# Will this change to a Trainium2 kernel pass its check?

The kernel runs 3 model parts in a row (gptneo, yuan, nllbd) on the 8 cores of one Trainium2 chip. It is written with Tile and Bass and kept as a source tree under src/, which a build step joins into one file. The check builds it, runs it in the instruction-level simulator with the race detector on, and compares the outputs with a reference. The source before the change passes.

## The change

~~~diff
--- a/src/schedule.py
+++ b/src/schedule.py
@@ -53,11 +53,11 @@
         qt, new = rope.run(k, qk)
         k.pool.wait(projected)
         memory.clear(k)
-        kept = []
+        emptied, kept = [], []
         for c in range(CHUNKS):
             if c + AHEAD < CHUNKS:
                 turned.append(keys.turn_chunk(k, c + AHEAD, landed[c + AHEAD], free))
-            scored = scores.chunk(k, c, turned[c][0], qt, kept)
+            scored = scores.chunk(k, c, turned[c][0], qt, emptied, kept)
         landed = [y_loads.cache(k, "v", c, (turned[c][1],)) for c in range(CHUNKS)]
         n_loads.memory(k, (projected, scored))
         normed, diag = soften.rows(k, kept[-1], new)
--- a/src/yuan/keys.py
+++ b/src/yuan/keys.py
@@ -1,5 +1,5 @@
 from src.common import evac, turn
-from src.yuan.config import BLOCKS, KEY_BANKS
+from src.yuan.config import BLOCKS, EARLY, KEY_BANKS
 EMPTIES = "DADAD"
 PER_BANK = 8
 def turn_chunk(k, c, landed, free):
@@ -14,6 +14,8 @@
         at = c * BLOCKS + j * PER_BANK
         free[bank] = evac.copy(k, lane, kt[:, at:at + PER_BANK, :].rearrange("p b s -> p (b s)"), k.half(bank), read)
         points.append(free[bank])
+        if c == EARLY and j == 0:
+            k.ends(read, "y_kt")
     k.ends(read, f"y_kv{c}")
     return points, read
 
--- a/src/yuan/plan.py
+++ b/src/yuan/plan.py
@@ -11,7 +11,7 @@
                ("y_rot", [128, 4, 2, 64], BF), ("y_qt", [128, 128, 2], BF), ("y_dg", [128, 2, 128], BF), ("y_pe", [128, RUN, 2, SPAN], F32),
                ("y_mt0", [128, 128], BF), ("y_mt1", [128, 128], BF), ("y_vnew", [128, 2, 128], BF), ("y_ys0", [64, 256], BF), ("y_ys1", [64, 256], BF))
     arena.plan("work", 0, ("y_high", [128, RUN, GROUPS, PACK], BF), ("y_low", [128, RUN, GROUPS, PACK], BF))
-    arena.plan("work", 8 * KB, ("y_own", [128, BLOCKS, PACK, 2], F32), ("y_sum", [128, BLOCKS, PACK], F32))
+    arena.plan("work", 8 * KB, ("y_own0", [128, BLOCKS, PACK, 2], F32), ("y_own1", [128, BLOCKS, PACK, 2], F32), ("y_sum", [128, BLOCKS, PACK], F32))
     arena.plan("work", 6 * KB, ("y_sq1", [128, 1024], BF), ("y_sq2", [128, 1024], BF))
     arena.plan("fixed", 7 * KB - 64, ("y_stat", [128, 16], F32))
     arena.plan("mail", 8 * KB, ("mix0", [128, 8, 128], BF), ("mix1", [128, 8, 128], BF), ("y1", [128, 8, 256], BF))
--- a/src/yuan/scores.py
+++ b/src/yuan/scores.py
@@ -1,25 +1,25 @@
 from src.common.kinds import OP
 from src.yuan.config import BLOCKS, PACK, PER_CHUNK, RUN, SCORE_BANKS
-def chunk(k, c, keys, queries, kept):
-    nc, dve, kt, qt = k.nc, k.dve, k.sb("y_kt"), k.sb("y_qt")
+def chunk(k, c, keys, queries, emptied, kept):
+    nc, dve, pool, kt, qt = k.nc, k.dve, k.pool, k.sb("y_kt"), k.sb("y_qt")
     out = k.bank(SCORE_BANKS[c % 2])[:, 0:BLOCKS * RUN].rearrange("p (n q) -> p n q", q=RUN)
-    k.pe.wait(queries, *keys, *kept[c - 2:c - 1] if c > 1 else ())
+    k.pe.wait(queries, *keys, *emptied[c - 2:c - 1] if c > 1 else ())
     for j in range(BLOCKS):
         group = c * PER_CHUNK + j // RUN
         m = nc.tensor.matmul(out=out[:, j, :], lhsT=kt[:, c * BLOCKS + j, :], rhs=qt[:, group * PACK:group * PACK + PACK, :].rearrange("e b h -> e (b h)"),
                              start=j == 0, stop=j == BLOCKS - 1, skip_group_check=True)
     p = k.pe.mark(m)
-    if c == 0:
-        k.ends(p, "y_kt")
-    own = k.sb("y_own")
-    dve.wait(p, *kept[-1:])
+    own = k.sb(f"y_own{c % 2}")
+    dve.wait(p, *kept[c - 2:c - 1] if c > 1 else ())
     mine = k.sb("blocks")[:].unsqueeze(1).broadcast_to([128, BLOCKS, RUN])
-    dve.wait(dve.mark(nc.vector.tensor_tensor(out=own[:].rearrange("p n b h -> p n (b h)"), in0=out, in1=mine, op=OP.mult)))
+    emptied.append(dve.mark(nc.vector.tensor_tensor(out=own[:].rearrange("p n b h -> p n (b h)"), in0=out, in1=mine, op=OP.mult)))
+    pool.wait(emptied[-1])
     score = k.sb("y_sum")
-    dve.wait(dve.mark(nc.vector.tensor_tensor(out=score[:], in0=own[:, :, :, 0], in1=own[:, :, :, 1], op=OP.add)))
+    pool.wait(*kept[-1:])
+    pool.wait(pool.mark(nc.gpsimd.tensor_tensor(out=score[:], in0=own[:, :, :, 0], in1=own[:, :, :, 1], op=OP.add)))
     score = score[:].rearrange("p (n a) b -> p n a b", a=RUN)
     high, low = (k.sb(n)[:, :, c * PER_CHUNK:c * PER_CHUNK + PER_CHUNK, :].rearrange("p a n b -> p n a b") for n in ("y_high", "y_low"))
-    dve.wait(dve.mark(nc.vector.tensor_copy(out=high, in_=score)))
-    kept.append(dve.mark(nc.vector.tensor_tensor(out=low, in0=score, in1=high, op=OP.subtract)))
+    pool.wait(pool.mark(nc.gpsimd.tensor_copy(out=high, in_=score)))
+    kept.append(pool.mark(nc.gpsimd.tensor_tensor(out=low, in0=score, in1=high, op=OP.subtract)))
     return p
 
~~~

## Review

The diff changes src/schedule.py around line 53, where memory.clear(k) stands just before the loop over CHUNKS whose scores now run partly on the Pool engine. What stands ahead on Pool there, and what runs after the loop?

~~~text
$ cat -n src/schedule.py | sed -n '1,80p'
1	from src.common import consts, vectors, warm
2	from src.common.exchange import Exchange
3	from src.common.kernel import Kernel
4	from src.gptneo import down, loads as g_loads, norm as g_norm, plan as g_plan, reduce, up
5	from src.gptneo.config import TURN_BANKS
6	from src.nllbd.config import CQ_BANK, UP_BANKS, WARM_BANK
7	from src.nllbd import cross, finish, loads as n_loads, memory, mlp, plan as n_plan, residual, rows, self_in, self_mix
8	from src.yuan import keys, loads as y_loads, norm as y_norm, out, plan as y_plan, project, rope, scores, soften, values
9	from src.yuan.config import AHEAD, CHUNKS, EARLY
10	def shards(cols, rows, vec):
11	    heads = (None, cols[1], None, None)
12	    return {**g_loads.shards(cols, rows, vec), **y_loads.shards(cols, heads), **n_loads.shards(cols, rows, vec)}
13	def run(tc, ins, outs, stack):
14	    k = Kernel(tc, ins, outs, stack)
15	    nc = tc.nc
16	    consts.place(k.arena)
17	    vectors.place(k.arena)
18	    g_plan.place(k.arena)
19	    y_plan.place(k.arena)
20	    n_plan.place(k.arena)
21	    x = Exchange(k, stack, ["parts0", "y0", "mix0", "mix1", "y1", "mixa", "mixc", "parts1", "y2"], 10)
22	    with k.stage("gptneo"):
23	        landed = g_loads.inputs(k)
24	        ups, downs = g_loads.weights(k)
25	        small = vectors.load_early(k)
26	        ident = consts.make(k)
27	        late = vectors.load_late(k)
28	        k.table("exp")
29	        spread = vectors.spread_early(k, small, ident, TURN_BANKS[1])
30	        h = g_norm.run(k, landed, spread, ident)
31	        k.table("gelu")
32	        hid, up_read = up.run(k, h, ups)
33	        key_loads = [y_loads.cache(k, "k", c, (up_read,)) for c in range(EARLY)]
34	        y_loads.weights(k)
35	        k.table("exp")
36	        vectors.spread_late(k, late, TURN_BANKS[0])
37	        down.run(k, hid, downs)
38	    x.swap_rows(k.arena.peek("parts0")[:], k.arena.peek("g_part")[:])
39	    free, turned = {}, []
40	    with k.stage("yuan_keys"):
41	        landed = key_loads + [y_loads.cache(k, "k", c, ()) for c in range(EARLY, CHUNKS)]
42	        y_loads.out_weights(k)
43	        for c in range(EARLY):
44	            turned.append(keys.turn_chunk(k, c, landed[c], free))
45	    with k.stage("gptneo_sum"):
46	        reduce.run(k)
47	    x.gather_rows(k.arena.peek("y0")[:], k.arena.peek("g_ys")[:])
48	    with k.stage("yuan"):
49	        for c in range(EARLY, AHEAD):
50	            turned.append(keys.turn_chunk(k, c, landed[c], free))
51	        tiles, root = y_norm.run(k)
52	        qk, v, projected = project.run(k, tiles, root)
53	        qt, new = rope.run(k, qk)
54	        k.pool.wait(projected)
55	        memory.clear(k)
56	        kept = []
57	        for c in range(CHUNKS):
58	            if c + AHEAD < CHUNKS:
59	                turned.append(keys.turn_chunk(k, c + AHEAD, landed[c + AHEAD], free))
60	            scored = scores.chunk(k, c, turned[c][0], qt, kept)
61	        landed = [y_loads.cache(k, "v", c, (turned[c][1],)) for c in range(CHUNKS)]
62	        n_loads.memory(k, (projected, scored))
63	        normed, diag = soften.rows(k, kept[-1], new)
64	        weights = soften.columns(k, normed)
65	        values.begin(k, v, diag)
66	        for c in range(4):
67	            mixed = values.chunk(k, c, landed[c], weights)
68	        values.finish(k, 0, mixed)
69	    x.gather(k.arena.peek("mix0")[:], k.arena.peek("y_mt0")[:])
70	    with k.stage("yuan_late"):
71	        for c in range(4, CHUNKS):
72	            mixed = values.chunk(k, c, landed[c], weights)
73	        values.finish(k, 1, mixed)
74	    x.gather(k.arena.peek("mix1")[:], k.arena.peek("y_mt1")[:])
75	    with k.stage("yuan_out_early"):
76	        out.run(k, 0)
77	    x.gather(k.arena.peek("y1")[0:64], k.arena.peek("y_ys0")[:])
78	    with k.stage("yuan_out"):
79	        memory_turned = memory.turned(k)
80	        out.run(k, 1)
~~~

The lines show k.pool.wait(projected) and memory.clear(k) ahead of the loop, turn_chunk at three places in two stages and soften.rows after the loop; Pool's own queue is not fully shown. The diff moves k.ends for y_kt and splits y_own: where are ends, stage and the tiles y_kt, y_own, y_sum, y_high, y_low defined or read?

~~~text
$ grep -rnE 'def (ends|stage|sb|half|bank|wait|mark|peek|plan)\b|y_own|y_sum|y_high|y_low|y_kt|EARLY\b|AHEAD|SCORE_BANKS|KEY_BANKS|CHUNKS =|BLOCKS, |RUN =|PACK =' src
src/schedule.py:9:from src.yuan.config import AHEAD, CHUNKS, EARLY
src/schedule.py:33:        key_loads = [y_loads.cache(k, "k", c, (up_read,)) for c in range(EARLY)]
src/schedule.py:41:        landed = key_loads + [y_loads.cache(k, "k", c, ()) for c in range(EARLY, CHUNKS)]
src/schedule.py:43:        for c in range(EARLY):
src/schedule.py:49:        for c in range(EARLY, AHEAD):
src/schedule.py:58:            if c + AHEAD < CHUNKS:
src/schedule.py:59:                turned.append(keys.turn_chunk(k, c + AHEAD, landed[c + AHEAD], free))
src/common/arena.py:21:    def plan(self, region, at, *rows):
src/common/arena.py:30:    def peek(self, name):
src/common/lane.py:12:    def mark(self, instruction):
src/common/lane.py:16:    def wait(self, *points):
src/common/vectors.py:6:EARLY = ("gptneo_g_m", "gptneo_b_m", "gptneo_b_up")
src/common/vectors.py:21:    return k.stream.group("early", k.nc.scalar, _loads(k, EARLY))
src/common/vectors.py:24:    loads = _loads(k, [v for v in (*GAINS, *BIASES) if v not in EARLY])
src/common/kernel.py:21:    def ends(self, point, *names):
src/common/kernel.py:32:    def stage(self, name):
src/yuan/config.py:2:CHUNKS = 8
src/yuan/config.py:3:RUN = 8
src/yuan/config.py:4:PACK = RUN // 2
src/yuan/config.py:9:EARLY, AHEAD = 2, 4
src/yuan/config.py:11:KEY_BANKS = (0, 1, 2, 3)
src/yuan/config.py:14:SCORE_BANKS = (4, 5)
src/yuan/values.py:2:from src.yuan.config import BLOCKS, CHUNKS, MIX_BANKS, PACK, PER_CHUNK, RUN
src/yuan/values.py:4:def bank(k, half):
src/yuan/plan.py:2:from src.yuan.config import BLOCKS, CHUNKS, GROUPS, PACK, RUN, SPAN
src/yuan/plan.py:5:    arena.plan("flow", 0, *((f"y_kv{c}", [128, BLOCKS, 128], BF) for c in range(CHUNKS)))
src/yuan/plan.py:6:    arena.plan("keys", 0, ("y_kt", [128, CHUNKS * BLOCKS, 128], BF))
src/yuan/plan.py:13:    arena.plan("work", 0, ("y_high", [128, RUN, GROUPS, PACK], BF), ("y_low", [128, RUN, GROUPS, PACK], BF))
src/yuan/plan.py:14:    arena.plan("work", 8 * KB, ("y_own", [128, BLOCKS, PACK, 2], F32), ("y_sum", [128, BLOCKS, PACK], F32))
src/yuan/soften.py:11:        for n in ("y_high", "y_low"):
src/yuan/soften.py:13:                                 start=a == 0 and n == "y_high", stop=a == RUN - 1 and n == "y_low", skip_group_check=True)
src/yuan/scores.py:2:from src.yuan.config import BLOCKS, PACK, PER_CHUNK, RUN, SCORE_BANKS
src/yuan/scores.py:4:    nc, dve, kt, qt = k.nc, k.dve, k.sb("y_kt"), k.sb("y_qt")
src/yuan/scores.py:5:    out = k.bank(SCORE_BANKS[c % 2])[:, 0:BLOCKS * RUN].rearrange("p (n q) -> p n q", q=RUN)
src/yuan/scores.py:13:        k.ends(p, "y_kt")
src/yuan/scores.py:14:    own = k.sb("y_own")
src/yuan/scores.py:16:    mine = k.sb("blocks")[:].unsqueeze(1).broadcast_to([128, BLOCKS, RUN])
src/yuan/scores.py:18:    score = k.sb("y_sum")
src/yuan/scores.py:21:    high, low = (k.sb(n)[:, :, c * PER_CHUNK:c * PER_CHUNK + PER_CHUNK, :].rearrange("p a n b -> p n a b") for n in ("y_high", "y_low"))
src/yuan/keys.py:2:from src.yuan.config import BLOCKS, KEY_BANKS
(43 lines in all)
~~~

The grep showed def ends and def stage in src/common/kernel.py at lines 21 and 32, EARLY as 2 and AHEAD as 4, and y_kt as one tile of region keys. Does ends only record a release point?

~~~text
$ cat -n src/common/kernel.py | sed -n '1,75p'
1	from contextlib import contextmanager
2	from src.common.arena import Arena
3	from src.common.banks import Banks
4	from src.common.lane import Lane
5	from src.common.stream import Stream
6	class Kernel:
7	    def __init__(self, tc, ins, outs, stack):
8	        nc = tc.nc
9	        self.tc, self.nc, self.ins, self.outs = tc, nc, ins, outs
10	        self.arena, self.banks = Arena(nc, stack), Banks(nc)
11	        self.sb, self.bank, self.half = self.arena.__getitem__, self.banks.floats, self.banks.halves
12	        self.pe, self.act = Lane(tc, "pe", nc.tensor), Lane(tc, "act", nc.scalar)
13	        self.dve, self.pool = Lane(tc, "dve", nc.vector), Lane(tc, "pool", nc.gpsimd)
14	        self.sp = Lane(tc, "sp", nc.sync)
15	        self.lanes = [self.pe, self.act, self.dve, self.pool, self.sp]
16	        self.section, self.done = 0, None
17	        self.stream = Stream(self)
18	        self.tables = {"exp": "natural_log_exp_and_others", "gelu": "gelu_apprx_tanh_and_others"}
19	    def lists(self, point, *tensors):
20	        self.done.setdefault((point.sem, point.value), []).extend(t[:] for t in tensors)
21	    def ends(self, point, *names):
22	        self.named.update(names)
23	        self.lists(point, *(self.arena.peek(n) for n in names))
24	    def set_apart(self):
25	        if (self.dve.sem, self.dve.count) in self.done:
26	            self.dve.mark(self.nc.vector.memset(self.sb("pad")[:, 0:1], 0.0))
27	        if (self.act.sem, self.act.count) in self.done:
28	            self.act.mark(self.nc.scalar.copy(out=self.sb("pad")[:, 1:2], in_=self.sb("eps")[:, 0:1]))
29	    def table(self, which):
30	        self.nc.scalar.preload_act_table_set(self.tables[which])
31	    @contextmanager
32	    def stage(self, name):
33	        self.section += 1
34	        self.done, self.named = {}, set()
35	        for lane in self.lanes:
36	            lane.restart(self.section)
37	        self.stream.restart()
38	        self.arena.used.clear()
39	        self.banks.used.clear()
40	        with self.tc.tile_critical(name=name, done=self.done):
41	            yield
42	            self.set_apart()
43	            last = [(lane.sem, lane.count) for lane in self.lanes if lane.count]
44	            used = [self.arena.peek(n) for n in sorted(self.arena.used - self.named)] + [self.banks.banks[i] for i in sorted(self.banks.used)]
45	            for key in last:
46	                self.done.setdefault(key, []).extend(t[:] for t in used)
~~~

Lines 19-23 and 43-46 of src/common/kernel.py show that ends records one release point and removes the name from the stage's final release list; whether Tile uses it for entry was not shown. The diff also adds a tile to the row planned in region work at 8 KB: which tiles lie at those offsets in src/yuan/plan.py, and with what shapes?

~~~text
$ cat -n src/yuan/plan.py | sed -n '1,25p'
1	from src.common.kinds import BF, F32
2	from src.yuan.config import BLOCKS, CHUNKS, GROUPS, PACK, RUN, SPAN
3	KB = 1024
4	def place(arena):
5	    arena.plan("flow", 0, *((f"y_kv{c}", [128, BLOCKS, 128], BF) for c in range(CHUNKS)))
6	    arena.plan("keys", 0, ("y_kt", [128, CHUNKS * BLOCKS, 128], BF))
7	    arena.plan("keys", 44 * KB, ("y_pn", [128, RUN, PACK, 2, SPAN], BF))
8	    arena.plan("near", 0, *((f"y_w{n}", [128, 16, 256], BF) for n in "qkvo"))
9	    arena.plan("near", 16 * KB, ("y_blk", [128, PACK, 2, RUN, GROUPS], BF))
10	    arena.plan("work", 0, ("y_h", [128, 16, 128], BF), ("y_qk", [128, 4, 2, 64], F32), ("y_t1", [128, 4, 2, 64], F32), ("y_t2", [128, 4, 2, 64], F32),
11	               ("y_rot", [128, 4, 2, 64], BF), ("y_qt", [128, 128, 2], BF), ("y_dg", [128, 2, 128], BF), ("y_pe", [128, RUN, 2, SPAN], F32),
12	               ("y_mt0", [128, 128], BF), ("y_mt1", [128, 128], BF), ("y_vnew", [128, 2, 128], BF), ("y_ys0", [64, 256], BF), ("y_ys1", [64, 256], BF))
13	    arena.plan("work", 0, ("y_high", [128, RUN, GROUPS, PACK], BF), ("y_low", [128, RUN, GROUPS, PACK], BF))
14	    arena.plan("work", 8 * KB, ("y_own", [128, BLOCKS, PACK, 2], F32), ("y_sum", [128, BLOCKS, PACK], F32))
15	    arena.plan("work", 6 * KB, ("y_sq1", [128, 1024], BF), ("y_sq2", [128, 1024], BF))
16	    arena.plan("fixed", 7 * KB - 64, ("y_stat", [128, 16], F32))
17	    arena.plan("mail", 8 * KB, ("mix0", [128, 8, 128], BF), ("mix1", [128, 8, 128], BF), ("y1", [128, 8, 256], BF))
~~~

The plan lines place the row that the diff enlarges in region work and name its tiles with their shapes. Which other files plan tiles in work, fixed or keys, and how large is each region?

~~~text
$ grep -rnE '"work"|"keys"|"fixed"|^[A-Z_, ]+ = |GROUPS =|BLOCKS =|PER_CHUNK =' src
src/gptneo/config.py:1:TILES = 16
src/gptneo/config.py:2:HIDDEN = 8
src/gptneo/config.py:3:UP_CHUNK = 2
src/gptneo/config.py:4:ROWS = 16
src/gptneo/config.py:5:TURN_BANKS = (2, 3)
src/gptneo/config.py:6:UP_BANKS = (0, 1)
src/gptneo/config.py:7:DOWN_BANKS = (4, 5, 6, 7)
src/gptneo/config.py:8:SUM_BANKS = (4, 5, 6, 7)
src/gptneo/plan.py:4:    arena.plan("work", 0, ("g_x", [128, 2048], BF), ("g_xn", [128, 2048], BF), ("g_h", [128, 16, 128], BF))
src/gptneo/plan.py:5:    arena.plan("work", 12 * 1024, ("g_stat", [128, 28], F32))
src/gptneo/plan.py:6:    arena.plan("work", 4 * 1024, ("g_part", [128, 2048], BF), ("g_hid", [128, 8, 128], BF))
src/gptneo/plan.py:7:    arena.plan("work", 12 * 1024, ("g_ys", [16, 2048], BF))
src/nllbd/config.py:1:TILES = 8
src/nllbd/config.py:2:MEM_TILES = 3
src/nllbd/config.py:3:HIDDEN = 4
src/nllbd/config.py:4:SCALE = 0.125
src/nllbd/config.py:5:ROW_BANKS = (0, 1)
src/nllbd/config.py:6:TURN_BANKS = (2, 3)
src/nllbd/config.py:7:MEM_BANKS = (4, 5, 6)
src/nllbd/config.py:8:CK_BANK, CV_BANK = 7, 4
src/nllbd/config.py:9:QKV_BANKS = (4, 5, 6)
src/nllbd/config.py:10:SELF_BANK, SELF_TURN, SELF_MIX = 7, 2, 3
src/nllbd/config.py:11:CQ_BANK, CROSS_BANKS, CROSS_TURN, CROSS_MIX = 6, (4, 5), (2, 3), 7
src/nllbd/config.py:12:WARM_BANK = 7
src/nllbd/config.py:13:UP_BANKS, DOWN_BANKS, SUM_BANK = (4, 5), (6, 7), 4
src/nllbd/plan.py:2:KB = 1024
src/nllbd/plan.py:4:    arena.plan("keys", 0, *((f"n_w{n}", [128, 8, 128], BF) for n in ("q", "k", "v", "cq", "ck", "cv")), ("n_wo", [128, 8, 1024], BF),
src/common/arena.py:3:KB = 1024
src/common/arena.py:4:REGIONS = {
src/common/arena.py:6:    "keys": 64 * KB,
src/common/arena.py:9:    "work": 16 * KB,
src/common/arena.py:10:    "fixed": 7 * KB,
src/common/arena.py:12:WIDTH = {BF: 2, F32: 4}
src/common/stream.py:2:RING = 12
src/common/kinds.py:2:BF = mybir.dt.bfloat16
src/common/kinds.py:4:OP = mybir.AluOpType
src/common/kinds.py:5:FN = mybir.ActivationFunctionType
src/common/kinds.py:6:AX = mybir.AxisListType
src/common/kinds.py:7:CORES = list(range(8))
src/common/kinds.py:8:EVERY = [CORES]
(82 lines in all)
~~~

The greps gave region work 16 KB and keys 64 KB but not BLOCKS. Hazards to weigh: y_own1 and y_sum over y_t2 or y_rot, the moved end of y_kt under n_wq and its neighbours, and Pool's queue behind memory.clear. What values of BLOCKS, PER_CHUNK, GROUPS, SPAN and PSUM banks does src/yuan/config.py set?

~~~text
$ cat -n src/yuan/config.py | sed -n '1,30p'
1	TILES = 16
2	CHUNKS = 8
3	RUN = 8
4	PACK = RUN // 2
5	SPAN = 128 // RUN
6	GROUPS = 128 // PACK
7	PER_CHUNK = GROUPS // CHUNKS
8	BLOCKS = PER_CHUNK * RUN
9	EARLY, AHEAD = 2, 4
10	SCALE = 0.088388348
11	KEY_BANKS = (0, 1, 2, 3)
12	TURN_BANKS = (6, 7)
13	QK_BANK, V_BANK, Q_BANK = 4, 5, 6
14	SCORE_BANKS = (4, 5)
15	FOLD_BANK, BACK_BANKS = 6, (7, 4)
16	MIX_BANKS = (0, 1)
17	OUT_BANKS = (2, 3)
~~~

RUN 8, PACK 4 and BLOCKS 32 follow from that file. In plan.py, y_t2 spans bytes 8192 to 10240 and y_rot 10240 to 11264; the new y_own0 takes 8192 to 9216, y_own1 9216 to 10240, y_sum 10240 to 10752, so y_sum now lies on y_rot. Who writes and reads y_rot and y_t2 in rope.run, and is its last reader before Pool's y_sum?

~~~text
$ cat -n src/yuan/rope.py | sed -n '1,45p'
1	from src.common import turn
2	from src.common.kinds import OP
3	from src.yuan.config import Q_BANK, SCALE
4	def run(k, ready):
5	    nc, dve = k.nc, k.dve
6	    qk, t1, t2, rot, stat, angle = (k.sb(n) for n in ("y_qk", "y_t1", "y_t2", "y_rot", "y_stat", "turn"))
7	    cos, sin = (angle[:, a:a + 64].unsqueeze(1).unsqueeze(1).broadcast_to([128, 4, 2, 64]) for a in (0, 64))
8	    dve.wait(ready)
9	    dve.mark(nc.vector.tensor_tensor(out=t1[:], in0=qk[:], in1=cos, op=OP.mult))
10	    dve.wait(dve.mark(nc.vector.tensor_tensor(out=t2[:], in0=qk[:], in1=sin, op=OP.mult)))
11	    dve.mark(nc.vector.tensor_tensor(out=rot[:, :, 0, :], in0=t1[:, :, 0, :], in1=t2[:, :, 1, :], op=OP.subtract))
12	    turned = dve.mark(nc.vector.tensor_tensor(out=rot[:, :, 1, :], in0=t1[:, :, 1, :], in1=t2[:, :, 0, :], op=OP.add))
13	    k.pe.wait(turned)
14	    q = turn.blocks(k, Q_BANK, [rot[:, i].rearrange("p a b -> p (a b)") for i in range(2)])
15	    dve.wait(q)
16	    pq = k.half(Q_BANK)[:, 0:256].rearrange("e (h t) -> e h t", h=2)
17	    qt = dve.mark(nc.vector.tensor_copy(out=k.sb("y_qt")[:].rearrange("e t h -> e h t"), in_=pq))
18	    for i in range(2):
19	        new = dve.mark(nc.vector.scalar_tensor_tensor(
20	            out=t1[:, 0:1].rearrange("p a b c -> p (a b c)"), in0=rot[:, i].rearrange("p a b -> p (a b)"), scalar=-SCALE,
21	            in1=rot[:, 2 + i].rearrange("p a b -> p (a b)"), op0=OP.mult, op1=OP.mult, accum_out=stat[:, 4 + i:5 + i]))
22	        dve.wait(new)
23	    return qt, new
~~~

Lines 14-22 of rope.py show q and both scalar_tensor_tensor readings of y_rot ahead of each later vector operation, with dve.wait(new) behind each; in the new code Pool's y_sum waits emptied[-1], a later vector mark. The schedule then calls soften.rows with kept[-1]. Which engine there waits it, and what else does it rely on the vector queue for?

~~~text
$ cat -n src/yuan/soften.py | sed -n '1,60p'
1	from src.common import turn
2	from src.common.kinds import AX, FN, OP
3	from src.yuan.config import BACK_BANKS, FOLD_BANK, GROUPS, PACK, RUN, SCALE, SPAN
4	def rows(k, kept, new):
5	    nc, pe, act, dve = k.nc, k.pe, k.act, k.dve
6	    s = k.bank(FOLD_BANK)[:, 0:256].rearrange("p (a h s) -> p a h s", a=RUN, h=2)
7	    e, pn, dg, stat = k.sb("y_pe"), k.sb("y_pn"), k.sb("y_dg"), k.sb("y_stat")
8	    fresh, top, low, gap, total = (stat[:, a:a + 2] for a in (4, 6, 8, 10, 12))
9	    pe.wait(kept)
10	    for a in range(RUN):
11	        for n in ("y_high", "y_low"):
12	            m = nc.tensor.matmul(out=s[:, a].rearrange("p h s -> p (h s)"), lhsT=k.sb(n)[:, a].rearrange("p n b -> p (n b)"), rhs=k.sb("fold")[:],
13	                                 start=a == 0 and n == "y_high", stop=a == RUN - 1 and n == "y_low", skip_group_check=True)
14	    dve.wait(pe.mark(m), new)
15	    dve.wait(dve.mark(nc.vector.tensor_reduce(out=top, in_=s.rearrange("p a h s -> p h a s"), axis=AX.XY, op=OP.max)))
16	    p = dve.mark(nc.vector.scalar_tensor_tensor(out=low, in0=top, scalar=-SCALE, in1=fresh, op0=OP.mult, op1=OP.min))
17	    dve.wait(p)
18	    g = dve.mark(nc.vector.tensor_tensor(out=gap, in0=low, in1=fresh, op=OP.subtract))
19	    act.wait(p)
20	    for i in range(2):
21	        act.mark(nc.scalar.activation(out=e[:, :, i, :], in_=s[:, :, i, :], func=FN.Exp, bias=low[:, i:i + 1], scale=SCALE, accum_out=total[:, i:i + 1]))
22	    act.wait(g)
23	    dve.wait(act.mark(nc.scalar.activation(out=gap, in_=gap, func=FN.Exp)))
24	    dve.wait(dve.mark(nc.vector.tensor_tensor(out=total, in0=total, in1=gap, op=OP.add)))
25	    dve.wait(dve.mark(nc.vector.reciprocal(out=total, in_=total)))
26	    for i in range(2):
27	        each = e[:, :, i, :].unsqueeze(2).broadcast_to([128, RUN, PACK, SPAN])
28	        p = dve.mark(nc.vector.tensor_scalar(out=pn[:, :, :, i, :], in0=each, scalar1=total[:, i:i + 1], scalar2=None, op0=OP.mult))
29	    dve.wait(dve.mark(nc.vector.tensor_tensor(out=gap, in0=gap, in1=total, op=OP.mult)))
30	    for i in range(2):
31	        d = dve.mark(nc.vector.tensor_scalar(out=dg[:, i, :], in0=k.sb("ident")[:], scalar1=gap[:, i:i + 1], scalar2=None, op0=OP.mult))
32	    return p, d
33	def columns(k, ready):
34	    nc, dve, pn, blk, half = k.nc, k.dve, k.sb("y_pn"), k.sb("y_blk"), GROUPS // 2
35	    k.pe.wait(ready)
36	    blocks = [pn[:, a].rearrange("p b h s -> p (b h s)") for a in range(RUN)]
37	    points = []
38	    back = [turn.blocks(k, BACK_BANKS[a // 8], blocks[a:a + 8]) for a in range(0, RUN, 8)]
39	    for g in (slice(0, half), slice(half, GROUPS)):
40	        for i in range(2):
41	            for j, p in enumerate(back):
42	                dve.wait(p)
43	                source = k.half(BACK_BANKS[j]).rearrange("p (a n b) -> p b a n", a=8, b=PACK)[:, :, :, g]
44	                own = k.sb("blocks")[:].rearrange("p (b h) -> p b h", h=2)[:, :, i].unsqueeze(2).unsqueeze(3).broadcast_to([128, PACK, 8, half])
45	                done = dve.mark(nc.vector.tensor_tensor(out=blk[:, :, i, 8 * j:8 * j + 8, g], in0=source, in1=own, op=OP.mult))
46	        points.append(done)
47	    return points
~~~

Lines 9, 14 and 15 of soften.py give the tensor engine kept[-1], now a Pool mark, and the later reductions follow its matmuls. Still open is the moved end: kernel.py line 40 passes done to tile_critical. How do lib/concourse and its stubs say Tile uses done?

~~~text
$ grep -rnE '\bdone\b.*(critical|dict|tensor|sem|release|None)|def tile_critical|done_?(map|keys|items)|done\.items|in done\b' lib/concourse
(library or docs, not printed)
~~~

The grep pointed to lib/concourse/tile_rust.pyi at line 849 for tile_critical, with a done argument keyed by semaphore and value at line 854. What does the text there say on which later accesses wait for a key of done, and on what happens when one tensor is named at two keys or used after its key?

~~~text
$ cat -n lib/concourse/tile_rust.pyi | sed -n '845,920p'
(library or docs, not printed)
~~~

The stub gives only the type of done and no rule, so its use by Tile stays unread. By the printed shapes, the first 8 KB of keys hold chunk 0 of y_kt and also n_wq, n_wk, n_wv and n_wcq. Schedule line 62 calls n_loads.memory(k, (projected, scored)): which loads fill the keys bytes, on which queue, and after which point?

~~~text
$ cat -n src/nllbd/loads.py | sed -n '1,70p'
1	from src.nllbd.config import HIDDEN, MEM_TILES, TILES
2	def shards(cols, rows, vec):
3	    out = {"nllbd_w_" + n: cols for n in ("q", "k", "v", "cq", "ck", "cv", "up")}
4	    out.update({"nllbd_b_" + n: vec for n in ("q", "k", "v", "cq", "ck", "cv", "up", "down")})
5	    return {**out, "nllbd_w_down": rows}
6	def _tiled(k, names, after=()):
7	    return [k.stream.load("n_w" + n, k.ins["nllbd_w_" + n].rearrange("(p k) n -> p k n", k=TILES), after=after) for n in names]
8	def _line(k, name, v):
9	    return k.stream.load(name, k.ins["nllbd_b_" + v].rearrange("(a n) -> a n", a=1))
10	def _whole(k, name, v, n):
11	    w = k.ins["nllbd_" + v].rearrange("(k p) n -> p k n", p=128)
12	    return [k.stream.load(name, w[:, t, :], lambda x: x[:, t, :]) for t in range(n)]
13	def memory(k, after):
14	    k.sp.wait(*after)
15	    _whole(k, "n_mem", "mem", MEM_TILES)
16	    _tiled(k, ("ck", "cv"))
17	def self_weights(k, after):
18	    qkv = _tiled(k, ("q", "k", "v"), after)
19	    line = _line(k, "n_bo", "o")
20	    _whole(k, "n_wo", "w_o", TILES)
21	    return qkv, line
22	def cross_weights(k, after):
23	    q, = _tiled(k, ("cq",), after)
24	    line = _line(k, "n_bco", "co")
25	    _whole(k, "n_wco", "w_co", TILES)
26	    return q, line
27	def mlp_weights(k, after):
28	    up = k.stream.load("n_up", k.ins["nllbd_w_up"].rearrange("(p k) n -> p k n", k=TILES), after=after)
29	    return up, _whole(k, "n_down", "w_down", HIDDEN)
~~~

Lines 13-16 of src/nllbd/loads.py put sp.wait(projected, scored) ahead of n_mem, n_wck and n_wcv, so the last score precedes them; of the other loads, n_wq, n_wk, n_wv, n_wcq and n_up are given an after, while n_wo, n_wco, n_down, n_bo and n_bco show none. Their queue is set elsewhere, unread. Pool now carries three marks more per chunk: how does src/common/lane.py, lines 12 and 16 by the grep, count, wait and restart semaphores?

~~~text
$ cat -n src/common/lane.py | sed -n '1,40p'
1	from typing import NamedTuple
2	class Point(NamedTuple):
3	    sem: object
4	    value: int
5	    section: int
6	class Lane:
7	    def __init__(self, tc, name, engine):
8	        self.engine, self.sem = engine, tc.alloc_semaphore(name)
9	        self.section, self.count, self.seen = 0, 0, {}
10	    def restart(self, section):
11	        self.section, self.count, self.seen = section, 0, {}
12	    def mark(self, instruction):
13	        instruction.then_inc(self.sem, 1)
14	        self.count += 1
15	        return Point(self.sem, self.count, self.section)
16	    def wait(self, *points):
17	        for p in points:
18	            if p is not None and p.section == self.section and self.seen.get(p.sem.num, 0) < p.value:
19	                self.engine.wait_ge(p.sem, p.value)
20	                self.seen[p.sem.num] = p.value
~~~

Lines 8-20 of lane.py answer it: one semaphore per lane, a count per mark, and waits kept only within a section. Unread are Tile's rule for done, the clearing of semaphores between stages and the stream's queue; they are weighed as open. Does the changed kernel pass the check?

## Verdict

1. The change splits y_own, moves three operations per chunk to Pool, releases a score bank at emptied and moves the end of y_kt.
2. Banks: chunk c waits emptied[c-2], the vector read of the same bank. y_own: the vector engine waits kept[c-2], after Pool's reads. y_sum: Pool waits kept[-1]. These waits point back to earlier chunks, so no cycle appears.
3. Memory (plan.py 10-15, BLOCKS 32): y_own0 is 8192-9216, y_own1 9216-10240, both on y_t2; y_sum is 10240-10752, newly on y_rot. rope.py 13-22 has the vector engine wait q, then wait each new; the first emptied mark follows, and Pool waits it. y_t2 is read before turned, hence before q. y_high and y_low lie on y_h; its readers were not opened, likely tensor-engine projections ahead of the scores.
4. soften.py 9: the tensor engine waits kept[-1], Pool's last low write, which follows the high writes; line 14 orders the reductions.
5. Counts: lane.py 8-20 gives each lane one semaphore.
6. Heaviest risk: y_kt now ends before its scores. nllbd/loads.py 13-16 waits scored, the last score, on sp before n_wck and n_wcv; later loads likely follow on that queue. Stream queue, Tile's done rule and semaphore clearing remain open, weighed as likely harmless.

Forecast: passes.

## The check

~~~text
tile_stack_gptneo_yuan_nllbd.py: 47 modules, 1100 lines
Relative error of output 0 in the simulator: 2.825e-03
Relative error of output 1 in the simulator: 4.173e-03
Relative error of output 2 in the simulator: 6.447e-03
1 passed
~~~

## What the pass rests on

The check passed, with relative errors up to 6.447e-03. A wait in the printed diff, dve.wait(p, *kept[c - 2:c - 1]), is the guard of y_own0 and y_own1 between Pool's read and the next vector write. What do the docs say about the race detector?

~~~text
$ grep -rnE 'RaceCondition|race detector|vector clock|happens.before' docs
(library or docs, not printed)
~~~

The grep pointed to memories/02-psum.md line 206, which speaks of unordered accesses of two engines to one PSUM bank and quadrant, and to 04-gpsimd-engine.md line 145, which speaks of the unwaited pair being reported where, in raw Bass, one Pool instruction reads partitions that a different core of the engine wrote in the preceding Pool instruction; neither line is about two engines on one SBUF tile. Does taking just the kept[c-2] wait from the vector engine's queue in scores.py make the check fail?

In src/yuan/scores.py the vector product of chunk c overwrites y_own0 or y_own1, which Pool's addition of chunk c-2 reads. Inside the loop, dve.wait on kept[c-2] is the printed edge from Pool back to the vector engine; emptied carries order only the other way, and the tensor engine waits emptied, not kept. Without it, the product of chunk 2 is likely unordered with Pool's reading of chunk 0, and the race detector should name y_own0 in a RaceCondition.

~~~diff
--- a/src/yuan/scores.py
+++ b/src/yuan/scores.py
@@ -10,7 +10,7 @@
                              start=j == 0, stop=j == BLOCKS - 1, skip_group_check=True)
     p = k.pe.mark(m)
     own = k.sb(f"y_own{c % 2}")
-    dve.wait(p, *kept[c - 2:c - 1] if c > 1 else ())
+    dve.wait(p)
     mine = k.sb("blocks")[:].unsqueeze(1).broadcast_to([128, BLOCKS, RUN])
     emptied.append(dve.mark(nc.vector.tensor_tensor(out=own[:].rearrange("p n b h -> p n (b h)"), in0=out, in1=mine, op=OP.mult)))
     pool.wait(emptied[-1])
~~~

The build should succeed and the simulated run should stop with a RaceCondition between the vector engine's write of y_own0 in chunk 2 and Pool's read of y_own0 in chunk 0.

~~~text
tile_stack_gptneo_yuan_nllbd.py: 47 modules, 1100 lines
E   concourse.bass_interp.WorkerRaceCondition: Worker process crashed during simulation: 1 (exit code 1), 2 (exit code 1), 3 (exit code 1), 4 (exit code 1), 5 (exit code 1), 6 (exit code 1), 7 (exit code 1), 8 (exit code 1)
E   Worker 1 raised bass_rust.RaceCondition: Single-core race (core 0)
E   WRITE(timed_kernel/y_own0_158) without proper synchronization with prior op READ(timed_kernel/y_own0_158) which is Pool instruction #49, but this WRITE is only synchronized with Pool instructions through #9.
E   Prior Instruction I-1049 :  PL TensorTensor wait:S[dve]>=65 out=[dt.float32@timed_kernel/y_sum_160_set:[[128, 128], [1, 128]]] in=[dt.float32@timed_kernel/y_own0_158_set:[[256, 128], [2, 128]], dt.float32@timed_kernel/y_own0_158_set+1:[[256, 128], [2, 128]]] op=AluOpType.add  update:S[pool]++1 layer=timed_kernel
E   Current Instruction I-1216 : DVE TensorTensor wait:S[pe]>=50 out=[dt.float32@timed_kernel/y_own0_158_set:[[256, 128], [1, 256]]] in=[dt.float32@bank4_set:[[512, 128], [1, 256]], dt.float32@timed_kernel/blocks_101_set:[[8, 128], [0, 32], [1, 8]]] op=AluOpType.mult  update:S[dve]++1 layer=timed_kernel
E   Prior READ AP: PhysicalAccessPattern(ap=[[256, 128], [2, 128]], offset=0, dtype=dt.float32, dynamic_ap_info=None, memref='timed_kernel/y_own0_158', memsetref='timed_kernel/y_own0_158_set', shape_register=None, bass_ap=None)
E   Current WRITE AP: PhysicalAccessPattern(ap=[[256, 128], [1, 256]], offset=0, dtype=dt.float32, dynamic_ap_info=None, memref='timed_kernel/y_own0_158', memsetref='timed_kernel/y_own0_158_set', shape_register=None, bass_ap=None)
E   Shadow view of prior READ:719
E   Shadow view of current WRITE:715
E   Prior Instruction Traceback:
E     File "test_sim_stack_gptneo_yuan_nllbd.py", line 1161, in test_tile_stack_gptneo_yuan_nllbd
E       _rtest()
E     File "test_sim_stack_gptneo_yuan_nllbd.py", line 867, in test_tile_stack_gptneo_yuan_nllbd
E       _ret = tile_stack_gptneo_yuan_nllbd_kernel(tc, ins, outs)
E     File "src/main.py:9, in tile_stack_gptneo_yuan_nllbd_kernel
E       schedule__run(tc, ins, outs, stack)
E     File "src/schedule.py:60, in schedule__run
E       scored = yuan_scores__chunk(k, c, turned[c][0], qt, emptied, kept)
E     File "src/yuan/scores.py:19, in yuan_scores__chunk
E       pool.wait(pool.mark(nc.gpsimd.tensor_tensor(out=score[:], in0=own[:, :, :, 0], in1=own[:, :, :, 1], op=common_kinds__OP.add)))
E   Current Instruction Traceback:
E     File "test_sim_stack_gptneo_yuan_nllbd.py", line 1161, in test_tile_stack_gptneo_yuan_nllbd
E       _rtest()
E     File "test_sim_stack_gptneo_yuan_nllbd.py", line 867, in test_tile_stack_gptneo_yuan_nllbd
E       _ret = tile_stack_gptneo_yuan_nllbd_kernel(tc, ins, outs)
E     File "src/main.py:9, in tile_stack_gptneo_yuan_nllbd_kernel
E       schedule__run(tc, ins, outs, stack)
E     File "src/schedule.py:60, in schedule__run
E       scored = yuan_scores__chunk(k, c, turned[c][0], qt, emptied, kept)
E     File "src/yuan/scores.py:15, in yuan_scores__chunk
E       emptied.append(dve.mark(nc.vector.tensor_tensor(out=own[:].rearrange("p n b h -> p n (b h)"), in0=out, in1=mine, op=common_kinds__OP.mult)))
E   caused by RuntimeError: in instruction I-1216: OpDebugInfo(OpDebugInfoData { op_name: None, tensorizer_id: None, filename: Some("tile_stack_gptneo_yuan_nllbd.py"), lineno: Some(887), bass_funcname: Some("yuan_scores__chunk"), kernel_name: Some("test_tile_stack_gptneo_yuan_nllbd:timed_kernel"), 
E   (The other workers' errors are in this exception's `raised`, and on stderr.)
1 failed
~~~

## Why

In src/yuan/scores.py Pool's addition reads y_own0 or y_own1, and from chunk 2 on the vector engine waits kept[c-2], a Pool mark set after that addition, before its product overwrites the same tile; Pool in turn waits emptied[-1] before it reads. With the kept[c-2] wait alone removed, worker 1's RaceCondition named the vector write of y_own0, synchronized with Pool instructions through #9, against Pool's prior read, #49. The runs do not isolate the moved end of y_kt, y_sum's place on y_rot or the emptied waits. In these runs and in the source before the change, the versions that passed put each repeated write of y_own, y_own0 or y_own1 in the loop after the kept mark of the chunk that had last used that tile; the version without that wait failed.

Read before the verdict: src/schedule.py:1-80, src/common/kernel.py:1-75, src/yuan/plan.py:1-25, src/yuan/config.py:1-30, src/yuan/rope.py:1-45, src/yuan/soften.py:1-60, lib/concourse/tile_rust.pyi:845-920, src/nllbd/loads.py:1-70, src/common/lane.py:1-40.
